# Will this change to a Trainium2 kernel pass its check?

The kernel runs 3 model parts in a row (ditl, mixerb, mamba370) on the 8 cores of one Trainium2 chip. It is written with Tile and Bass and kept as a source tree under src/, which a build step joins into one file. The check builds it, runs it in the instruction-level simulator with the race detector on, and compares the outputs with a reference. The source before the change passes.

## The change

~~~diff
--- a/src/common/stream.py
+++ b/src/common/stream.py
@@ -3,16 +3,20 @@
     def __init__(self, tc, name, engine):
         self.engine = engine
         self.sems = [tc.alloc_semaphore(f"stream_{name}{i}") for i in range(RING[name])]
+        self.paced = tc.alloc_semaphore(f"paced_{name}")
         self.issued, self.landed = 0, [0] * RING[name]
 class Stream:
     def __init__(self, prog):
         self.prog = prog
         tc, nc = prog.tc, prog.nc
         self.queues = {n: Queue(tc, n, e) for n, e in (("sp", nc.sync), ("act", nc.scalar), ("pool", nc.gpsimd))}
-    def run(self, name, loads, queue="sp"):
+    def run(self, name, loads, queue="sp", after=None):
         q, done = self.queues[queue], {}
         start = list(q.landed)
         with self.prog.tc.tile_critical(name=name, done=done):
+            if after is not None:
+                q.engine.keepalive_nop([q.engine.lower_ap(after[:])]).then_inc(q.paced, 1)
+                done[(q.paced, 1)] = [after[:]]
             for tensor, pieces in loads:
                 i = q.issued % len(q.sems)
                 if q.landed[i] > start[i]:
--- a/src/mamba370/loads.py
+++ b/src/mamba370/loads.py
@@ -21,7 +21,7 @@
         matrix(sb("w_om"), ins["mamba370_w_o"][:, :]),
     ]
 def own_values(prog):
-    w, first = prog.sb("w_in"), prog.rank["pool"] * 256
+    w, first = prog.sb("w_in"), prog.rank["sp"] * 256
     return [(w, [(w[:, :, 256:512], tiles_of(prog.ins["mamba370_w_u"][:, bass.ds(first, 256)]))])]
 def spec():
     cores = ("core_a", "core_b", "hbm")
--- a/src/schedule.py
+++ b/src/schedule.py
@@ -22,21 +22,23 @@
         mod.first(prog)
         prog.exchange.gather("mod_a", prog.sb("mod_mine_a"))
         load_own(prog)
-        load_rest(prog)
+        load_ditl(prog)
         ditl(prog)
         mixer(prog)
         mamba(prog)
-def load_rest(prog):
+def load_ditl(prog):
     vec = prog.sb("vec_b")
     vectors = vector_rows(vec, mixerb_loads.vectors(prog.ins)) + mamba_loads.vectors(prog, vec)
-    loads = ditl_loads.rest(prog) + mixerb_loads.rows(prog) + [(vec, vectors)]
-    loads += mixerb_loads.block(prog, 0) + mixerb_loads.block(prog, 1) + mamba_loads.all_of(prog)
-    prog.stream.run("loads_rest", loads)
+    prog.stream.run("loads_ditl", ditl_loads.rest(prog) + mixerb_loads.rows(prog) + [(vec, vectors)])
 def load_own(prog):
     vec = prog.sb("vec_b")
     prog.read_rank("pool")
     loads = ditl_loads.sliced(prog, consts.dram(prog.nc)) + [(vec, mamba_loads.own_taps(prog, vec))]
-    prog.stream.run("loads_own", loads + mamba_loads.own_values(prog), "pool")
+    prog.stream.run("loads_own", loads, "pool")
+def load_later(prog):
+    prog.read_rank("sp")
+    loads = mixerb_loads.block(prog, 1) + mamba_loads.all_of(prog) + mamba_loads.own_values(prog)
+    prog.stream.run("loads_later", loads, after=prog.sb("y0_all_b"))
 def ditl(prog):
     sb, exchange = prog.sb, prog.exchange
     consts.columns(prog, "m", 7)
@@ -54,6 +56,7 @@
     for half in "ba":
         proj.project(prog, half)
         exchange.gather("h2_" + half, sb("h2_" + half))
+    prog.stream.run("loads_block0", mixerb_loads.block(prog, 0), after=sb("h2_all_a"))
     ffn.up(prog, "b")
     ffn.down(prog, "b")
     exchange.scatter("part_b", sb("part_b"))
@@ -67,6 +70,7 @@
     exchange.scatter("part_a", sb("part_a"))
 def mixer(prog):
     sb, exchange = prog.sb, prog.exchange
+    load_later(prog)
     consts.columns(prog, "b", 7)
     token_mix.sums_of_up(prog, 0)
     block.run(prog, 0, sb("y0_all_b"))
~~~

## Review

The diff splits one load critical into loads_ditl, loads_block0 and loads_later, adds a paced semaphore with a keepalive_nop on the queue engine, and moves the w_u slice from the pool queue to the sp queue. This call reads the whole of src/common/stream.py: how does a load critical issue its DMAs, count its semaphores and declare what is done?

~~~text
$ cat -n src/common/stream.py | sed -n '1,24p'
1	RING = {"sp": 12, "act": 4, "pool": 4}
2	class Queue:
3	    def __init__(self, tc, name, engine):
4	        self.engine = engine
5	        self.sems = [tc.alloc_semaphore(f"stream_{name}{i}") for i in range(RING[name])]
6	        self.issued, self.landed = 0, [0] * RING[name]
7	class Stream:
8	    def __init__(self, prog):
9	        self.prog = prog
10	        tc, nc = prog.tc, prog.nc
11	        self.queues = {n: Queue(tc, n, e) for n, e in (("sp", nc.sync), ("act", nc.scalar), ("pool", nc.gpsimd))}
12	    def run(self, name, loads, queue="sp"):
13	        q, done = self.queues[queue], {}
14	        start = list(q.landed)
15	        with self.prog.tc.tile_critical(name=name, done=done):
16	            for tensor, pieces in loads:
17	                i = q.issued % len(q.sems)
18	                if q.landed[i] > start[i]:
19	                    q.engine.wait_ge(q.sems[i], q.landed[i] - start[i])
20	                for dst, src in pieces:
21	                    q.engine.dma_start(dst, src).then_inc(q.sems[i], 16)
22	                    q.landed[i] += 16
23	                done.setdefault((q.sems[i], q.landed[i] - start[i]), []).append(tensor[:])
24	                q.issued += 1
~~~

stream.py showed run as a tile_critical with a done map, and the diff shows only parts of src/schedule.py. This call reads its first 80 lines: in which program order do the load criticals, the gathers, the scatters and the layers stand before the change?

~~~text
$ cat -n src/schedule.py | sed -n '1,80p'
1	from src.common import consts
2	from src.common.program import Program
3	from src.common.loading import vector_rows
4	from src.ditl import loads as ditl_loads
5	from src.ditl import attention, ffn, finish, mod, norm1, output, own, proj, qkv
6	from src.mamba370 import layer as mamba_layer
7	from src.mamba370 import loads as mamba_loads
8	from src.mamba370 import norm as mamba_norm
9	from src.mamba370 import out as mamba_out
10	from src.mamba370 import output as mamba_output
11	from src.mamba370 import setup as mamba_setup
12	from src.mixerb import block, enter, sums, token_mix
13	from src.mixerb import loads as mixerb_loads
14	from src.mixerb import output as mixerb_output
15	def run(tc, ins, outs):
16	    prog = Program(tc, ins, outs)
17	    with tc.manual_schedule(), prog.exchange.open() as handle:
18	        prog.exchange.attach(handle)
19	        prog.stream.run("loads_vectors", ditl_loads.vectors(prog), "act")
20	        prog.stream.run("loads_first", ditl_loads.first(prog))
21	        consts.first(prog)
22	        mod.first(prog)
23	        prog.exchange.gather("mod_a", prog.sb("mod_mine_a"))
24	        load_own(prog)
25	        load_rest(prog)
26	        ditl(prog)
27	        mixer(prog)
28	        mamba(prog)
29	def load_rest(prog):
30	    vec = prog.sb("vec_b")
31	    vectors = vector_rows(vec, mixerb_loads.vectors(prog.ins)) + mamba_loads.vectors(prog, vec)
32	    loads = ditl_loads.rest(prog) + mixerb_loads.rows(prog) + [(vec, vectors)]
33	    loads += mixerb_loads.block(prog, 0) + mixerb_loads.block(prog, 1) + mamba_loads.all_of(prog)
34	    prog.stream.run("loads_rest", loads)
35	def load_own(prog):
36	    vec = prog.sb("vec_b")
37	    prog.read_rank("pool")
38	    loads = ditl_loads.sliced(prog, consts.dram(prog.nc)) + [(vec, mamba_loads.own_taps(prog, vec))]
39	    prog.stream.run("loads_own", loads + mamba_loads.own_values(prog), "pool")
40	def ditl(prog):
41	    sb, exchange = prog.sb, prog.exchange
42	    consts.columns(prog, "m", 7)
43	    consts.columns(prog, "a", 7)
44	    mod.add_ones(prog)
45	    norm1.normalize(prog)
46	    qkv.project(prog)
47	    attention.attend(prog)
48	    exchange.gather("mod_b", sb("mod_mine_b"))
49	    for half in "ba":
50	        exchange.scatter("mix_" + half, sb("mixT_" + half))
51	    mod.add_rest(prog)
52	    own.biases(prog)
53	    consts.later(prog)
54	    for half in "ba":
55	        proj.project(prog, half)
56	        exchange.gather("h2_" + half, sb("h2_" + half))
57	    ffn.up(prog, "b")
58	    ffn.down(prog, "b")
59	    exchange.scatter("part_b", sb("part_b"))
60	    ffn.up(prog, "a")
61	    finish.finish(prog, "b")
62	    exchange.gather("y0_b", sb("y0_b"))
63	    enter.stats(prog, 0, sb("y0_b"))
64	    exchange.gather_rows("stat0", sb("stat_row"))
65	    ffn.down(prog, "a")
66	    exchange.let_pass("y0_all_b")
67	    exchange.scatter("part_a", sb("part_a"))
68	def mixer(prog):
69	    sb, exchange = prog.sb, prog.exchange
70	    consts.columns(prog, "b", 7)
71	    token_mix.sums_of_up(prog, 0)
72	    block.run(prog, 0, sb("y0_all_b"))
73	    exchange.scatter("partm0", sb("partm0"))
74	    finish.finish(prog, "a")
75	    output.store(prog, "b")
76	    token_mix.sums_of_up(prog, 1)
77	    sums.add(prog, 0, sb("x2_own"))
78	    exchange.gather("x2", sb("x2_own"))
79	    enter.stats(prog, 1, sb("x2_own"))
80	    exchange.gather_rows("stat1", sb("stat_row"))
~~~

The schedule showed gathers, scatters and let_pass as methods of prog.exchange. This call reads src/common/exchange.py: which instructions write h2_all_a and y0_all_b?

~~~text
$ cat -n src/common/exchange.py | sed -n '1,25p'
1	from src.common.names import BUFFER
2	class Exchange:
3	    def __init__(self, prog):
4	        self.prog = prog
5	        self.slot = {name: i for i, name in enumerate(BUFFER)}
6	    def open(self):
7	        outs = [self.prog.sb(name)[:] for name in dict.fromkeys(BUFFER.values())]
8	        return self.prog.tc.collective(replica_groups=[list(range(8))], sems=len(BUFFER), shared_outs=outs)
9	    def attach(self, handle):
10	        self.handle = handle
11	    def _send(self, name, mine, **pattern):
12	        sem, every = self.handle.sems[self.slot[name]], self.prog.sb(BUFFER[name])
13	        inc = self.handle.remote_dma_broadcast_einops(every[:], mine[:], remote_sem=sem, **pattern)
14	        self.handle.wait_inc(sem, inc, acquire=[every[:]])
15	    def gather(self, name, mine):
16	        dims = " ".join("abcd"[: len(mine.shape) - 1])
17	        self._send(name, mine, repeat=f"R p {dims} -> S p R {dims}")
18	    def scatter(self, name, mine):
19	        dims = " ".join("abcd"[: len(mine.shape) - 2])
20	        self._send(name, mine, rearrange=f"R p S {dims} -> S p R {dims}")
21	    def gather_rows(self, name, mine):
22	        self._send(name, mine, repeat="R p w t -> S p w R t")
23	    def let_pass(self, buffer):
24	        nc = self.prog.nc
25	        nc.gpsimd.keepalive_nop([nc.gpsimd.lower_ap(self.prog.sb(buffer)[:])])
~~~

The diff moves own_values to the sp rank register in src/mamba370/loads.py. This call reads that file: which tiles and which columns of w_in do all_of, own_values and own_taps write, and with which rank?

~~~text
$ cat -n src/mamba370/loads.py | sed -n '1,30p'
1	import concourse.bass as bass
2	from src.common.loading import matrix, tiles_of, vector_rows
3	from src.mamba370.config import G_A, G_O, TAP_PG, TAP_VAL, W_DT, W_GATE
4	def vectors(prog, vec):
5	    ins, taps = prog.ins, prog.ins["mamba370_taps"]
6	    out = vector_rows(vec, [(ins["mamba370_g_a"], G_A, 8), (ins["mamba370_g_o"], G_O, 2)])
7	    for i, first in enumerate((2176, 2048)):
8	        out.append((vec[TAP_PG + 4 * i : TAP_PG + 4 * i + 4, :], taps[:, first : first + 128]))
9	    return out
10	def own_taps(prog, vec):
11	    taps, first = prog.ins["mamba370_taps"], prog.rank["pool"] * 256
12	    return [(vec[TAP_VAL + 4 * i : TAP_VAL + 4 * i + 4, :], taps[:, bass.ds(first + i * 128, 128)]) for i in range(2)]
13	def all_of(prog):
14	    sb, ins = prog.sb, prog.ins
15	    heads = [(sb("heads")[:, 4 * i : 4 * i + 4], ins["mamba370_" + n][:].partition_broadcast(128)) for i, n in enumerate(("dt_bias", "a_log", "skip"))]
16	    w = sb("w_in")
17	    parts = [(0, 256, ins["mamba370_w_u"][:, 2048:2304]), (W_GATE, 256, ins["mamba370_w_z"][:, :]), (W_DT, 4, ins["mamba370_w_dt"][:, :])]
18	    return [
19	        (sb("heads"), heads),
20	        (w, [(w[:, :, at : at + n], tiles_of(src)) for at, n, src in parts]),
21	        matrix(sb("w_om"), ins["mamba370_w_o"][:, :]),
22	    ]
23	def own_values(prog):
24	    w, first = prog.sb("w_in"), prog.rank["pool"] * 256
25	    return [(w, [(w[:, :, 256:512], tiles_of(prog.ins["mamba370_w_u"][:, bass.ds(first, 256)]))])]
26	def spec():
27	    cores = ("core_a", "core_b", "hbm")
28	    out = {"mamba370_" + n: (None, cores) for n in ("w_z", "w_dt")}
29	    out |= {"mamba370_" + n: (cores,) for n in ("dt_bias", "a_log", "skip", "g_o")}
30	    return out | {"mamba370_w_o": (cores, None)}
~~~

The diff moves the two mixer blocks into later criticals built from src/mixerb/loads.py. This call reads that file: which tiles do block, rows and vectors write?

~~~text
$ cat -n src/mixerb/loads.py | sed -n '1,24p'
1	from src.common.loading import matrix
2	from src.mixerb.config import B_T, B_TD
3	def vectors(ins):
4	    out = []
5	    for i in (0, 1):
6	        out += [(ins[f"mixerb_g_c{i}"], 12 * i, 6), (ins[f"mixerb_b_c{i}"], 12 * i + 6, 6)]
7	        out += [(ins[f"mixerb_b_c{i}up"], 24 + 3 * i, 3), (ins[f"mixerb_b_c{i}down"], 30 + 6 * i, 6)]
8	        out += [(ins[f"mixerb_b_tu{i}"], 42 + 3 * i, 3)]
9	    return out
10	def block(prog, i):
11	    sb, ins = prog.sb, prog.ins
12	    out = [(sb(f"g_t{i}"), [(sb(f"g_t{i}")[:], ins[f"mixerb_g_t{i}"][:].partition_broadcast(128))])]
13	    keys = (("tu", f"w_tu{i}"), ("td", f"w_td{i}"), ("cu", f"w_c{i}up"), ("cd", f"w_c{i}down"))
14	    return out + [matrix(sb(f"{name}{i}"), ins["mixerb_" + key][:, :]) for name, key in keys]
15	def rows(prog):
16	    sb, ins = prog.sb, prog.ins
17	    parts = [(B_TD[i], 256, f"mixerb_b_td{i}") for i in (0, 1)] + [(B_T[i], 768, f"mixerb_b_t{i}") for i in (0, 1)]
18	    return [(sb("rows"), [(sb("rows")[0:1, at : at + n], ins[name][:].unsqueeze(0)) for at, n, name in parts])]
19	def spec():
20	    cores = ("core_a", "core_b", "hbm")
21	    out = {}
22	    for i in (0, 1):
23	        out |= {f"mixerb_w_c{i}up": (None, cores), f"mixerb_b_c{i}up": (cores,), f"mixerb_w_c{i}down": (cores, None)}
24	    return out
~~~

The load criticals also use ditl_loads.first, rest and sliced. This call reads src/ditl/loads.py: which tiles do they write, and which of them use a rank register?

~~~text
$ cat -n src/ditl/loads.py | sed -n '1,34p'
1	import concourse.bass as bass
2	from src.common.loading import matrix, vector_rows
3	from src.ditl.config import B_DN, B_K, B_O, B_Q, B_UP
4	def vectors(prog):
5	    sb, ins = prog.sb, prog.ins
6	    names = (("b_q", B_Q, 1), ("b_k", B_K, 1), ("b_o", B_O, 8), ("b_up", B_UP, 4), ("b_down", B_DN, 8))
7	    return [
8	        (sb("cond_in"), [(sb("cond_in")[:], ins["ditl_cond"][:, :])]),
9	        (sb("b_v"), [(sb("b_v")[:], ins["ditl_b_v"][:].unsqueeze(0))]),
10	        (sb("vec_m"), vector_rows(sb("vec_m"), [(ins["ditl_b_mod"], 0, 48)])),
11	        (sb("vec_a"), vector_rows(sb("vec_a"), [(ins["ditl_" + name], row, n) for name, row, n in names])),
12	    ]
13	def first(prog):
14	    sb, ins = prog.sb, prog.ins
15	    out = [(sb("w_mod_a"), [(sb("w_mod_a")[:], ins["ditl_w_mod"][:, 0:2048])])]
16	    out += [(sb(f"x{j}"), [(sb(f"x{j}")[:], ins["ditl_x"][j * 128 : (j + 1) * 128, :])]) for j in range(4)]
17	    return out + [matrix(sb("w_" + n), ins["ditl_w_" + n][:, :]) for n in "kqv"]
18	def sliced(prog, eye):
19	    sb, ins, pid = prog.sb, prog.ins, prog.rank["pool"]
20	    own = [(sb("xo")[32 * i : 32 * i + 32, :], ins["ditl_x"][bass.ds(pid * 32 + 256 * i, 32), :]) for i in range(2)]
21	    return [
22	        (sb("xo"), own),
23	        (sb("pick32"), [(sb("pick32")[:], eye[:, bass.ds(pid * 32, 32)].rearrange("(j p) c -> p j c", p=128))]),
24	    ]
25	def rest(prog):
26	    sb, ins = prog.sb, prog.ins
27	    mod, w = sb("w_mod_b"), ins["ditl_w_mod"]
28	    parts = [(mod[:, i : i + 256], w[:, 2048 + i : 2304 + i]) for i in range(0, 4096, 256)]
29	    return [(mod, parts)] + [matrix(sb(name), ins["ditl_" + key][:, :]) for name, key in (("w_o", "w_o"), ("w_up", "w_up"), ("w_dn", "w_down"))]
30	def spec():
31	    cores = ("core_a", "core_b", "hbm")
32	    out = {"ditl_" + n: (None, cores) for n in ("cond", "w_q", "w_k", "w_v", "w_up")}
33	    out |= {"ditl_" + n: (cores,) for n in ("b_q", "b_k", "b_v", "b_up")}
34	    return out | {"ditl_w_mod": (cores, None), "ditl_w_down": (cores, None)}
~~~

The loads show that mixerb and mamba tiles move to later criticals: g_t, tu, td, cu, cd, heads, w_in and w_om. This call lists their mentions in src/: which code reads each?

~~~text
$ grep -rnE '"(heads|w_in|w_om|rows|vec_b)"|f?"(g_t|tu|td|cu|cd)(\{|[01])|(y0_all|h2_all)|"_all_"' src
src/ditl/output.py:7:        turn_rows(prog, sec, prog.sb("y0_all_" + half), FT, rows, BANKS, (prog.act, prog.dve))
src/ditl/ffn.py:9:    sb, h2, hid = prog.sb, prog.sb("h2_all_" + half), prog.sb("hid_" + half)
src/mixerb/rows.py:10:    st, h, xn, gain = sb("row_stats"), sb("ht"), sb("xn"), sb(f"g_t{block}")
src/mixerb/loads.py:12:    out = [(sb(f"g_t{i}"), [(sb(f"g_t{i}")[:], ins[f"mixerb_g_t{i}"][:].partition_broadcast(128))])]
src/mixerb/loads.py:18:    return [(sb("rows"), [(sb("rows")[0:1, at : at + n], ins[name][:].unsqueeze(0)) for at, n, name in parts])]
src/mixerb/channel_mix.py:8:    made = up_gelu(prog, sec, sb(f"cu{block}"), [hc[:, ft, :] for ft in range(FT)], hid, bias, UP_BANKS, ready, (None, None, copied[0]))
src/mixerb/channel_mix.py:9:    down_parts(prog, sec, sb(f"cd{block}"), hid, sb(f"partm{block}"), made, DOWN_BANKS, free=(copied[0], copied[1]))
src/mixerb/token_mix.py:8:    h, u, tu, td, line, ones, w1 = sb("ht"), sb("u"), sb(f"tu{block}"), sb(f"td{block}"), sb("rows"), sb("ones_row"), sb("w1")
src/mixerb/token_mix.py:48:    tu, out = sb(f"tu{block}"), prog.banks.f32(W1_BANK)[0:1, 0:384]
src/schedule.py:30:    vec = prog.sb("vec_b")
src/schedule.py:36:    vec = prog.sb("vec_b")
src/schedule.py:66:    exchange.let_pass("y0_all_b")
src/schedule.py:72:    block.run(prog, 0, sb("y0_all_b"))
src/common/names.py:4:    "h2_b": "h2_all_b", "h2_a": "h2_all_a",
src/common/names.py:6:    "y0_b": "y0_all_b", "y0_a": "y0_all_a",
src/common/names.py:9:    "rms": "rms_all", "partu": "partu_all", "y2": "h2_all_a",
src/common/memory_map.py:23:_put("rows", [1, 2176], BF16, "boot", "sum1")
src/common/memory_map.py:32:_put("vec_b", [74, 128], BF16, "boot", "attn")
src/common/memory_map.py:37:_put("heads", [128, 12], BF16, "boot", "end")
src/common/memory_map.py:59:    _put(f"g_t{_i}", [128, 768], BF16, "boot", "sum1")
src/common/memory_map.py:60:    _put(f"tu{_i}", [128, 2, 384], BF16, "boot", "sum1")
src/common/memory_map.py:61:    _put(f"td{_i}", [128, 3, 256], BF16, "boot", "sum1")
src/common/memory_map.py:62:    _put(f"cu{_i}", [128, 6, 384], BF16, "boot", "sum1")
src/common/memory_map.py:63:    _put(f"cd{_i}", [128, 3, 768], BF16, "boot", "sum1")
src/common/memory_map.py:64:_put("w_in", [128, 8, 772], BF16, "boot", "min")
src/common/memory_map.py:65:_put("w_om", [128, 2, 1024], BF16, "boot", "mout")
src/common/memory_map.py:132:    _put("h2_all_" + _h, [128, 8, 8, 32], BF16, "boot", "end")
src/common/memory_map.py:134:    _put("y0_all_" + _h, [128, 8, 8, 32], BF16, "boot", "end")
src/mamba370/proj.py:7:    y, w, out = sb("y1_all"), sb("w_in"), prog.banks.f32(DT_BANK)
src/mamba370/proj.py:16:    nc, pe, y, w = prog.nc, prog.pe, prog.sb("y1_all"), prog.sb("w_in")
src/mamba370/norm.py:13:    nc, dve, w, col = prog.nc, prog.dve, prog.sb("w_in"), prog.sb("col_b")
src/mamba370/output.py:7:        turn_rows(prog, sec, prog.sb("h2_all_a"), FT, rows, BANKS, (prog.act, prog.dve))
src/mamba370/decay.py:7:    src, heads = prog.banks.f32(DT_BANK), sb("heads")
src/mamba370/setup.py:13:        pool.after(pool.up(nc.gpsimd.tensor_copy(skip[:], sb("heads")[:, SKIP : SKIP + 4])))
src/mamba370/setup.py:18:        sec.free(m, diag, col, ub, skip, sb("heads"), sb("ident"))
src/mamba370/loads.py:15:    heads = [(sb("heads")[:, 4 * i : 4 * i + 4], ins["mamba370_" + n][:].partition_broadcast(128)) for i, n in enumerate(("dt_bias", "a_log", "skip"))]
src/mamba370/loads.py:16:    w = sb("w_in")
src/mamba370/loads.py:19:        (sb("heads"), heads),
src/mamba370/loads.py:21:        matrix(sb("w_om"), ins["mamba370_w_o"][:, :]),
src/mamba370/loads.py:24:    w, first = prog.sb("w_in"), prog.rank["pool"] * 256
(41 lines in all)
~~~

Program order alone does not show what tile_critical does with a done map whose counts restart at zero; its rules may stand in the pages on Tile. This call lists mentions in docs/ of tile_critical, done, keepalive_nop, lower_ap and wait_inc: what rule covers a semaphore used in several criticals?

~~~text
$ grep -rnE 'tile_critical|done=|keepalive_nop|lower_ap|wait_inc' docs
(library or docs, not printed)
~~~

The diff calls keepalive_nop and lower_ap on the queue engine, and src/common/exchange.py line 14 calls wait_inc. This call looks for them and for partition_id in lib/concourse: where are they defined?

~~~text
$ grep -rnE 'keepalive_nop|def (lower_ap|wait_inc|partition_id)\b' lib/concourse
(library or docs, not printed)
~~~

In docs/trainium-docs/programming-models/02-tile.md the grep pointed to lines 118 to 170: with done=, each count starts anew at a section's entry, which lets two sections list one semaphore, and a tile listed under more than one key is done once every such key is reached. This call reads lines 116 to 178: what restricts the body?

~~~text
$ cat -n docs/trainium-docs/programming-models/02-tile.md | sed -n '116,178p'
(library or docs, not printed)
~~~

02-tile.md lines 137 to 178 say, for semaphores listed in done=, that the entry count is added to the body's own wait_ge, that an increment made on this core is held until the count of the section before is reached, and that a tile listed under more than one key needs them all. lib/concourse/tile.py has wait_inc at line 727, as an earlier grep showed. This call reads the lines around it: what does acquire do, and is a sync reader of the acquired buffer held until the data arrives?

~~~text
$ cat -n lib/concourse/tile.py | sed -n '722,800p'
(library or docs, not printed)
~~~

lib/concourse/tile.py lines 737 to 742 say that, where acquire= names a buffer that the peers wrote, whatever this core reads or writes there afterwards waits for the arrivals. src/mamba370/loads.py writes w_in at columns 0, 256, W_GATE and W_DT, and src/common/names.py maps y2 onto h2_all_a. This call looks for the constants and the buffer map in src/: do the four column ranges overlap, and which exchanges write h2_all_a?

~~~text
$ grep -rnE 'W_GATE|W_DT|all_[ab]"|def (matrix|tiles_of|vector_rows)|return .*rearrange|class Phase|PHASE =|NAMES' src
src/ditl/mod.py:51:    return prog.sb("mod")[:].rearrange("p (c t) -> p c t", c=6)
src/ditl/qkv.py:60:    return prog.dve.up(prog.nc.vector.tensor_copy(prog.sb("val")[:].rearrange("p j c -> p (j c)"), prog.banks.f32(V_BANK)))
src/schedule.py:66:    exchange.let_pass("y0_all_b")
src/schedule.py:72:    block.run(prog, 0, sb("y0_all_b"))
src/common/banks.py:14:        return self.pairs[i][:].rearrange("p (b c) -> p b c", b=2)[:, :, :cols]
src/common/names.py:2:    "mod_a": "mod_all_a", "mod_b": "mod_all_b",
src/common/names.py:3:    "mix_b": "mix_all_b", "mix_a": "mix_all_a",
src/common/names.py:4:    "h2_b": "h2_all_b", "h2_a": "h2_all_a",
src/common/names.py:5:    "part_b": "part_all_b", "part_a": "part_all_a",
src/common/names.py:6:    "y0_b": "y0_all_b", "y0_a": "y0_all_a",
src/common/names.py:9:    "rms": "rms_all", "partu": "partu_all", "y2": "h2_all_a",
src/common/memory_map.py:128:_put("mod_all_a", [128, 8, 16], F32, "boot", "end", at=166_400)
src/common/memory_map.py:129:_put("mod_all_b", [128, 8, 32], F32, "boot", "end")
src/common/phases.py:6:PHASE = {name: i for i, name in enumerate(ORDER)}
src/common/loading.py:4:    return v.rearrange("(n p) -> n p", p=128)
src/common/loading.py:5:def tiles_of(w):
src/common/loading.py:6:    return w.rearrange("(k p) c -> p k c", p=128)
src/common/loading.py:7:def vector_rows(tile, parts):
src/common/loading.py:9:def matrix(tile, w):
src/mamba370/proj.py:3:from src.mamba370.config import DT_BANK, GATE_BANK, HEADS, KT, T, U_BANKS, W_DT, W_GATE, W_U
src/mamba370/proj.py:11:                inst = nc.tensor.matmul(out[32 * q : 32 * q + 32, j * HEADS : (j + 1) * HEADS], y[:, 4 * j + q, ft, :], w[:, ft, W_DT : W_DT + HEADS],
src/mamba370/proj.py:25:        m = channels(prog, out[:, i * T : (i + 1) * T], W_GATE + 128 * i)
src/mamba370/config.py:9:W_U, W_GATE, W_DT, W_COLS = (128, 0, 256, 384), 512, 768, 772
src/mamba370/output.py:7:        turn_rows(prog, sec, prog.sb("h2_all_a"), FT, rows, BANKS, (prog.act, prog.dve))
src/mamba370/decay.py:46:    return dve.up(nc.vector.tensor_scalar(sb("neg_run")[:].rearrange("p j h -> p (j h)"), out[:, 0 : 2 * HEADS], -1.0, None, ALU.mult))
src/mamba370/conv.py:18:    return act.up(nc.scalar.activation(sb("sg")[:].rearrange("p i t -> p (i t)"), sb("gu")[:].rearrange("p i t -> p (i t)"), ACTF.Silu))
src/mamba370/loads.py:3:from src.mamba370.config import G_A, G_O, TAP_PG, TAP_VAL, W_DT, W_GATE
src/mamba370/loads.py:17:    parts = [(0, 256, ins["mamba370_w_u"][:, 2048:2304]), (W_GATE, 256, ins["mamba370_w_z"][:, :]), (W_DT, 4, ins["mamba370_w_dt"][:, :])]
~~~

src/mamba370/config.py line 9 gives W_GATE 512 and W_DT 768. Of the readers of the late tiles, src/mamba370/norm.py line 13 takes w_in with DVE, token_mix.py lines 8 and 48 take tu and td, and setup.py line 13 reads heads on pool. These readers hold nothing that y0_all_b needs. partition_id on sync, and the semaphore total, stay unread. Does the changed kernel pass?

## Verdict

1. Change: loads_rest becomes three sp sections; two start with a sync keepalive_nop on h2_all_a or y0_all_b. own_values moves from pool to sp.
2. Memory: the moved tiles are marked from boot (memory_map.py 37, 59-65).
3. Late reads: block 0 is traced before sums_of_up(0), and load_later precedes sums_of_up(1). By 02-tile.md 153, each reader waits for the done value. Previously the done maps of loads_rest and, for own_values, of loads_own gave these waits.
4. w_in: columns 0-255, 256-511, 512-767 and 768-771 are disjoint (config.py 9). Its two keys must both be reached (02-tile.md 147).
5. Counts: loads_first issues 8 entries (1+4+3), loads_ditl 6 (4+1+1), block 0 5, loads_later 9 (5+3+1). With 12 semaphores, none repeats within a section. Across sections, increments wait for the previous count (line 157), also for paced_sp.
6. Deadlock weighs most. The nops follow the gathers of h2_a and y0_b; ditl uses w_up and w_dn from loads_ditl, ahead on sp. Tile's wait_inc covers arrivals.
7. y2 overwrites h2_all_a (names.py 9), but the nop precedes block 0's loads, on which partm0 and, by program order, likely y2 depend.
8. Open: sync's partition_id and dynamic DMA, and the semaphore total; refusal is unlikely.

Forecast: passes.

## The check

~~~text
tile_stack_ditl_mixerb_mamba370.py: 56 modules, 1757 lines
Relative error of output 0 in the simulator: 2.312e-03
Relative error of output 1 in the simulator: 5.176e-03
Relative error of output 2 in the simulator: 6.714e-03
1 passed
~~~

## What the pass rests on

The check printed 1 passed, with relative errors 2.312e-03, 5.176e-03 and 6.714e-03, so the changed kernel passes, and nothing named a fault in partition_id or the semaphore total. This patch takes the own_values entry for w_in out of the done map and keeps its key. Does the check then find w_in read too early?

In loads_later, w_in is filled by two entries: three pieces counted on one semaphore and the own_values piece, columns 256 to 511, on another. With done=, a reader of w_in behind the section is held until all keys that list w_in are reached (02-tile.md 147 and 153). With own_values' key left without its tile, Tile should make fold_gain on DVE wait for the three pieces alone. The own_values DMA then has no order against DVE's reads and writes of w_in, so the race detector should report a data race there.

~~~diff
--- a/src/common/stream.py
+++ b/src/common/stream.py
@@ -24,6 +24,7 @@
                 for dst, src in pieces:
                     q.engine.dma_start(dst, src).then_inc(q.sems[i], 16)
                     q.landed[i] += 16
-                done.setdefault((q.sems[i], q.landed[i] - start[i]), []).append(tensor[:])
+                own = name == "loads_later" and pieces is loads[-1][1]
+                done.setdefault((q.sems[i], q.landed[i] - start[i]), []).extend([] if own else [tensor[:]])
                 q.issued += 1
 
~~~

The build should succeed, then the race detector should report a RaceCondition (data race) on w_in, between the own_values DMA on the sp queue and a DVE instruction of fold_gain.

~~~text
tile_stack_ditl_mixerb_mamba370.py: 56 modules, 1758 lines
E   concourse.bass_interp.WorkerRaceCondition: Worker process crashed during simulation: 1 (exit code 1), 2 (exit code 1), 3 (exit code 1), 4 (exit code 1), 5 (exit code 1), 6 (exit code 1), 7 (exit code 1), 8 (exit code 1)
E   Worker 1 raised bass_rust.RaceCondition: Single-core race (core 0)
E   READ(timed_kernel/w_in_147) without proper synchronization with prior op WRITE(timed_kernel/w_in_147) that updates stream_sp3 to 64, but this READ only waited on stream_sp3 >= 48. The prior op is SDMA packets on HWDGE queue of SP (qSPDynamicHW) engines 0,1,2,3,4,5,6,7,8,9,10,11,12,13,14,15 (#80 on engine 0).
E   Prior Instruction I-1437 :  SP DMACopy wait:S[stream_sp3]>=48 out=[dt.bfloat16@timed_kernel/w_in_147_set+256:[[6176, 128], [772, 8], [1, 256]], R64[SP_bcreg0_lo:SP_bcreg0_hi]] in=[dt.bfloat16@mamba370_w_u_set:R[SP_tmp_4059][[2304, 128], [294912, 8], [1, 256]], R64[SP_bcreg0_lo:SP_bcreg0_hi]] queue=qSPDynamicHW mode=Copy oob_is_err=True cce_op=AluOpType.bypass single_packet=False ant_dge_precooked=True  update:S[stream_sp3]+=16 layer=timed_kernel
E   Current Instruction I-2381 : DVE TensorScalarPtr wait:S[lane_dve]>=133 out=[dt.bfloat16@timed_kernel/w_in_147_set+4632:[[6176, 128], [1, 772]]] in=[dt.bfloat16@timed_kernel/w_in_147_set+4632:[[6176, 128], [1, 772]], dt.float32@timed_kernel/col_b_114_set+54:[[74, 128], [1, 1]]] op0=AluOpType.mult reverse0=False op1=AluOpType.bypass reverse1=False apply_transpose=False is_tensor_scalar_addr=False is_scalar_tensor_tensor=False is_tensor_tensor_scan=False negate_second_output=False  update:S[lane_dve]++1 layer=timed_kernel
E   Prior WRITE AP: PhysicalAccessPattern(ap=[[6176, 128], [772, 8], [1, 256]], offset=256, dtype=dt.bfloat16, dynamic_ap_info=None, memref='timed_kernel/w_in_147', memsetref='timed_kernel/w_in_147_set', shape_register=None, bass_ap=None)
E   Current READ AP: PhysicalAccessPattern(ap=[[6176, 128], [1, 772]], offset=4632, dtype=dt.bfloat16, dynamic_ap_info=None, memref='timed_kernel/w_in_147', memsetref='timed_kernel/w_in_147_set', shape_register=None, bass_ap=None)
E   Shadow view of prior WRITE:1168
E   Shadow view of current READ:1553
E   Prior Instruction Traceback:
E     File "test_sim_stack_ditl_mixerb_mamba370.py", line 1161, in test_tile_stack_ditl_mixerb_mamba370
E       _rtest()
E     File "test_sim_stack_ditl_mixerb_mamba370.py", line 867, in test_tile_stack_ditl_mixerb_mamba370
E       _ret = tile_stack_ditl_mixerb_mamba370_kernel(tc, ins, outs)
E     File "src/main.py:8, in tile_stack_ditl_mixerb_mamba370_kernel
E       schedule__run(tc, ins, outs)
E     File "src/schedule.py:27, in schedule__run
E       schedule__mixer(prog)
E     File "src/schedule.py:73, in schedule__mixer
E       schedule__load_later(prog)
E     File "src/schedule.py:41, in schedule__load_later
E       prog.stream.run("loads_later", loads, after=prog.sb("y0_all_b"))
E     File "src/common/stream.py:25, in run
E       q.engine.dma_start(dst, src).then_inc(q.sems[i], 16)
E   Current Instruction Traceback:
E     File "test_sim_stack_ditl_mixerb_mamba370.py", line 1161, in test_tile_stack_ditl_mixerb_mamba370
E       _rtest()
E     File "test_sim_stack_ditl_mixerb_mamba370.py", line 867, in test_tile_stack_ditl_mixerb_mamba370
E       _ret = tile_stack_ditl_mixerb_mamba370_kernel(tc, ins, outs)
E     File "src/main.py:8, in tile_stack_ditl_mixerb_mamba370_kernel
E       schedule__run(tc, ins, outs)
E     File "src/schedule.py:27, in schedule__run
E       schedule__mixer(prog)
E     File "src/schedule.py:91, in schedule__mixer
E       mamba370_norm__fold_gain(prog)
E     File "src/mamba370/norm.py:16, in mamba370_norm__fold_gain
E       last = [dve.up(nc.vector.tensor_scalar(w[:, f, :], w[:, f, :], gain(f), None, mamba370_norm__ALU.mult)) for f in (6, 7)][-1]
E   caused by RuntimeError: in instruction I-2381: OpDebugInfo(OpDebugInfoData { op_name: None, tensorizer_id: None, filename: Some("tile_stack_ditl_mixerb_mamba370.py"), lineno: Some(1195), bass_funcname: Some("mamba370_norm__fold_gain"), kernel_name: Some("test_tile_stack_ditl_mixerb_mamba370:timed_kernel"), 
E   (The other workers' errors are in this exception's `raised`, and on stderr.)
1 failed
~~~

## Why

`loads_later` fills `w_in` through two entries on the sp queue: three pieces from `all_of`, and the `own_values` piece. `Stream.run` in `src/common/stream.py` lists `w_in` in the done map under each entry's semaphore count. By 02-tile.md, with done=, later code that depends on a section's use of a listed tile is held to its value, or to all values if several keys list it. The changed kernel passed. With `w_in` removed from the `own_values` key alone, worker 1 raised RaceCondition: the DVE read in `fold_gain` had waited only for `stream_sp3` >= 48, while the `own_values` DMA raises it to 64. The runs isolate neither the paced nops nor the split. The check passed where each load entry writing `w_in` listed it in a done map, in one section or two, and failed where one did not.

Read before the verdict: src/common/stream.py:1-24, src/schedule.py:1-80, src/common/exchange.py:1-25, src/mamba370/loads.py:1-30, src/mixerb/loads.py:1-24, src/ditl/loads.py:1-34, docs/trainium-docs/programming-models/02-tile.md:116-178, lib/concourse/tile.py:722-800.
